# Will this change to a Trainium2 kernel pass its check?

The kernel runs 3 model parts in a row (dcn, ernie, nllbd) on the 8 cores of one Trainium2 chip. It is written with Tile and Bass and kept as a source tree under src/, which a build step joins into one file. The check builds it, runs it in the instruction-level simulator with the race detector on, and compares the outputs with a reference. The source before the change passes.

## The change

~~~diff
--- a/src/ernie/plan.py
+++ b/src/ernie/plan.py
@@ -74,7 +74,7 @@
     at = lambda kb: B_WORK + int(kb * KB)
     return blocks(
         (at(0), ("sq_yB", "a_o", "a_o", [128, 8, 512], BF)),
-        (at(0), ("shareB", "n_self", "n_mlp", [128, 8, 8, 64], BF)),
+        (at(0), *((f"shareB{i}", "n_self", "n_mlp", [128, 8, 4, 64], BF) for i in range(2))),
         (
             at(8),
             ("rstdB", "a_o", "a_mlp", [128, 512], F32),
@@ -82,7 +82,7 @@
             *((f"rawB{i}", "a_o", "a_mlp", [128, 512], BF) for i in range(3)),
             ("prodB", "a_o", "a_mlp", [128, 2, 512], BF),
         ),
-        (at(8), ("partsB", "n_self", "end", [128, 8, 512], BF)),
+        (at(8), *((f"partsB{i}", "n_self", "end", [128, 8, 256], BF) for i in range(2))),
         (
             at(21),
             ("qB", "a_qkv", "n_self", [128, 2, 512], BF),
--- a/src/ernie/share.py
+++ b/src/ernie/share.py
@@ -11,16 +11,12 @@
                 s.done(ready, out)
         s.done(ready, k[weight], act)
 def evacuate(k, w, chunks, banks):
-    share, T, n = k["share" + w.name], w.tokens, 512 // w.tokens
-    with k.section(f"share {w.name}{chunks[0]}", w.chain) as s:
-        for i in range(0, len(chunks), n):
-            bank, c = k.bank(banks[i // n]), chunks[i]
-            out = share[:, :, c : c + n, :].rearrange("p r c t -> p c r t")
-            source = bank[:, :].rearrange("p (c r t) -> p c r t", c=n, r=8)
-            if i // n % 2:
-                done = s.ACT.mark(k.nc.scalar.copy(out, source))
-            else:
-                done = s.DVE.mark(k.nc.vector.tensor_copy(out, source))
+    half, at = chunks[0] // 4, chunks[0] % 4
+    share = k[f"shareB{half}"]
+    with k.section(f"share B{chunks[0]}", w.chain) as s:
+        for i, bank in enumerate(k.bank(b) for b in banks):
+            out, source = share[:, :, at + i, :], bank.rearrange("p (r t) -> p r t", r=8)
+            done = s.ACT.mark(k.nc.scalar.copy(out, source)) if i else s.DVE.mark(k.nc.vector.tensor_copy(out, source))
             s.done(done, bank, share)
 def all_of(k, w, name, weight, act, banks):
     share, T = k["share" + w.name], w.tokens
--- a/src/ernie/tokens.py
+++ b/src/ernie/tokens.py
@@ -7,10 +7,13 @@
 F = mybir.ActivationFunctionType
 def sum_parts(k, w, s, bank):
     warm(k, bank, 3)
-    for r in range(8):
-        mm = k.nc.tensor.matmul(bank[:, : 8 * w.own], lhsT=k["ident"][:, :], rhs=k["parts" + w.name][:, r, :], start=r == 0, stop=r == 7)
-    ready = s.PE.mark(mm)
-    s.done(ready, k["parts" + w.name])
+    names = ["partsA"] if w.name == "A" else ["partsB0", "partsB1"]
+    n = 8 * w.own // len(names)
+    for i, name in enumerate(names):
+        for r in range(8):
+            mm = k.nc.tensor.matmul(bank[:, i * n : i * n + n], lhsT=k["ident"][:, :], rhs=k[name][:, r, :], start=r == 0, stop=r == 7)
+        ready = s.PE.mark(mm)
+        s.done(ready, k[name])
     s.wait(k.dve, ready)
     return bank[:, : 8 * w.own].rearrange("p (c t) -> p c t", c=8)
 def out_residual(k, w, bank):
--- a/src/ernie/wave_b.py
+++ b/src/ernie/wave_b.py
@@ -37,7 +37,10 @@
             share.products(k, B, name, weight, k[act], (2 * i, 2 * i + 1), banks(i))
         if i:
             share.evacuate(k, B, (2 * i - 2, 2 * i - 1), banks(i - 1))
-    return {f"{prefix}{i}": lambda i=i: product(i) for i in range(5)} | opening(exchange.swap, k, "partsB", lambda: heads(k["shareB"]), prefix)
+    pieces = {f"{prefix}{i}": lambda i=i: product(i) for i in range(5)}
+    for half, label in enumerate("xy"):
+        pieces |= opening(exchange.swap, k, f"partsB{half}", lambda half=half: heads(k[f"shareB{half}"]), prefix + label)
+    return pieces
 def residual(k):
     pieces = {"x1": lambda: tokens.out_residual(k, B, k.bank(2)), "h2": lambda: tokens.out_norm(k, B, k.bank(2))}
     return pieces | opening(exchange.gather, k, "h2_allB", lambda: flat(k["h2B"]), "h")
--- a/src/schedule.py
+++ b/src/schedule.py
@@ -88,7 +88,7 @@
     with exchange.gather(k, mixed, "a1") as send:
         attend.attend(k, "self", k["n_k"], [k["n_v"][:, :]], 96, b_v, (0, 1), True, lambda: beside("s10"))
         send(k["n_mix"][:, :])
-    beside("open_o o0 o1 o2 o3 o4 send_o rA3")
+    beside("open_ox o0 o1 o2 send_ox open_oy o3 o4 send_oy rA3")
     state.project(k, "xn0", "xn1", "n_o", (0, 1))
     state.centred(k, "xn1", 0)
     k.at("n_cross")
@@ -113,7 +113,7 @@
     with exchange.gather(k, root, "a0") as send:
         nllbd_mlp.finish(k, (0, 1))
         send(k["y2rows"][:, :])
-    beside("open_d d0 d1 d2 d3 d4 send_d")
+    beside("open_dx d0 d1 d2 send_dx open_dy d3 d4 send_dy")
     nllbd_mlp.order(k)
     k.sp.dma_start(k.outs[2][:, :], k["y2out"][:, :])
     k.at("b_o")
~~~

## Review

The diff splits shareB and partsB into halves and opens two swaps where wave_b.py opened one. This look starts at the wave_b.py hunk: how do product, opening, heads and banks order the halves, and which banks does each product use?

~~~text
$ cat -n src/ernie/wave_b.py | sed -n '1,75p'
1	from src.common import exchange
2	from src.common.views import flat, heads, own_tokens
3	from src.dcn import output
4	from src.ernie import attend_b, mlp, project, share, tokens
5	from src.ernie.config import A, B
6	def projections(k, rank):
7	    def scales():
8	        own_tokens(k, rank, B)
9	        project.scales(k, B, k.bank(3))
10	    def chunk(c):
11	        if c < 4:
12	            project.chunk_product(k, B, c, k.bank(4 + c))
13	        if 0 < c < 4:
14	            project.chunk_swap(k, B, c - 1, k.bank(3 + c))
15	        if c > 1:
16	            project.chunk_turn(k, B, c - 2, k.bank(2 + c))
17	    def last():
18	        project.chunk_turn(k, B, 3, k.bank(7))
19	        chunk(4)
20	        project.values(k, B, k.bank(3))
21	    return {"scales": scales, "turns": last} | {f"p{c}": lambda c=c: chunk(c) for c in range(4)}
22	def attention(k):
23	    return {f"s{n}": lambda n=n: attend_b.piece(k, B, n) for n in range(attend_b.PIECES)}
24	def opening(kind, k, dst, src, prefix):
25	    held = {}
26	    def enter():
27	        held["context"] = kind(k, k[dst][:, :, :], "b")
28	        held["send"] = held["context"].__enter__()
29	    def leave():
30	        held["send"](src())
31	        held["context"].__exit__(None, None, None)
32	    return {f"open {prefix}": enter, f"send {prefix}": leave}
33	def shared(k, prefix, name, weight, act):
34	    banks = lambda i: (4, 5) if i % 2 == 0 else (6, 7)
35	    def product(i):
36	        if i < 4:
37	            share.products(k, B, name, weight, k[act], (2 * i, 2 * i + 1), banks(i))
38	        if i:
39	            share.evacuate(k, B, (2 * i - 2, 2 * i - 1), banks(i - 1))
40	    return {f"{prefix}{i}": lambda i=i: product(i) for i in range(5)} | opening(exchange.swap, k, "partsB", lambda: heads(k["shareB"]), prefix)
41	def residual(k):
42	    pieces = {"x1": lambda: tokens.out_residual(k, B, k.bank(2)), "h2": lambda: tokens.out_norm(k, B, k.bank(2))}
43	    return pieces | opening(exchange.gather, k, "h2_allB", lambda: flat(k["h2B"]), "h")
44	def feed_forward(k):
45	    banks = lambda m: (k.bank(4), k.bank(5)) if m % 2 == 0 else (k.bank(6), k.bank(7))
46	    pieces = {}
47	    for m in range(3):
48	        pieces[f"g{m}"] = lambda m=m: mlp.products(k, B, m, banks(m)[0], None)
49	        pieces[f"u{m}"] = lambda m=m: mlp.products(k, B, m, None, banks(m)[1])
50	        pieces[f"a{m}"] = lambda m=m: mlp.activate(k, B, m, *banks(m))
51	    return pieces
52	def rows_of_y0(k):
53	    one = lambda wave, pair: lambda: output.rows_of(k, wave, pair, k.bank(3), pair % 2, "side")
54	    return {f"r{wave.name}{pair}": one(wave, pair) for wave in (A, B) for pair in range(4)}
55	def last(k):
56	    tokens.down_residual(k, B, k.bank(2))
57	    tokens.rows(k, B, k.bank(2))
58	def pieces(k, rank):
59	    out = projections(k, rank) | attention(k) | shared(k, "o", "mix W_o B", "w_o", "mixB") | residual(k)
60	    return out | rows_of_y0(k) | feed_forward(k) | shared(k, "d", "hid W_down B", "w_down", "hidB") | {"y1": lambda: last(k)}
~~~

wave_b.py lines 35-39 evacuate chunks 0-3 by o2 and 4-7 in o3 and o4, banks 4/5 alternating with 6/7; line 40 hands exchange.swap to opening, which opens it on stream "b" (line 27). From that call: which buffers, semaphores and counts does a swap use, and do they allow two swaps in a row?

~~~text
$ cat -n src/common/exchange.py | sed -n '1,80p'
1	from contextlib import contextmanager
2	from concourse import mybir
3	from concourse.replica_groups import CoreAddress, get_dma_mask_from_physical, logical_to_physical_core_id
4	from concourse.tile import Entry
5	GROUP = [list(range(8))]
6	ARMS = 128
7	POOL, SP = mybir.EngineType.Pool, mybir.EngineType.SP
8	def rank_of(arm):
9	    return arm.logical % 8
10	def route(arm, rank):
11	    here = arm.pa.phys
12	    there = logical_to_physical_core_id(arm.logical - rank_of(arm) + rank)
13	    to, mask = CoreAddress.from_physical(there), get_dma_mask_from_physical(here, there)
14	    return dict(pid=to.pnc, routing_id=to.rid, dma_engine_mask=mask), bin(mask).count("1")
15	def entry(hearers):
16	    table = {}
17	    for core in range(ARMS):
18	        here, chip = logical_to_physical_core_id(core), core - core % 8
19	        row = []
20	        for rank in hearers(core % 8):
21	            there = logical_to_physical_core_id(chip + rank)
22	            mask = get_dma_mask_from_physical(here, there)
23	            row.append((there, (mask & -mask).bit_length() - 1))
24	        table[here] = tuple(row)
25	    return Entry(first=tuple(table[here] for here in range(ARMS)))
26	@contextmanager
27	def opened(k, dst, stream, send, entry=None):
28	    outs = dst if isinstance(dst, list) else [dst]
29	    with k.tc.collective(entry=entry, replica_groups=GROUP, shared_outs=outs, sems=1, stream=stream) as cc:
30	        yield lambda src: send(cc, dst, src)
31	def pair(k, dst, stream="pair"):
32	    def send(cc, dst, src):
33	        (arrived,) = cc.sems
34	        for arm in k.tc.SwitchCoreId([POOL], n=ARMS):
35	            to, engines = route(arm, rank_of(arm) ^ 1)
36	            cc.remote_dma(dst, src, remote_sem=arrived, **to)
37	        cc.wait_inc(arrived, engines, acquire=[dst])
38	    return opened(k, dst, stream, send, entry(lambda rank: [rank ^ 1]))
39	def broadcast(cc, dst, src, **pattern):
40	    (arrived,) = cc.sems
41	    cc.wait_inc(arrived, cc.remote_dma_broadcast_einops(dst, src, remote_sem=arrived, **pattern), acquire=[dst])
42	def gather(k, dst, stream):
43	    return opened(k, dst, stream, lambda cc, dst, src: broadcast(cc, dst, src, repeat="R p f -> S p R f"))
44	def swap(k, dst, stream):
45	    return opened(k, dst, stream, lambda cc, dst, src: broadcast(cc, dst, src, rearrange="R p S f -> S p R f"))
46	def to_root(k, dsts, stream, slot=lambda dst, r: dst[r]):
47	    def send(cc, dsts, sources):
48	        (arrived,) = cc.sems
49	        for arm in k.tc.SwitchCoreId([POOL], n=ARMS):
50	            to, _ = route(arm, 0)
51	            for dst, src in zip(dsts, sources):
52	                cc.remote_dma(slot(dst, rank_of(arm)), src, remote_sem=arrived, **to)
53	            if rank_of(arm) == 0:
54	                total = len(dsts) * sum(bin(get_dma_mask_from_physical(logical_to_physical_core_id(arm.logical + r), arm.pa.phys)).count("1") for r in range(8))
55	                cc.wait_inc(arrived, total, acquire=dsts)
56	    return opened(k, dsts, stream, send, entry(lambda rank: range(1, 8) if rank == 0 else []))
57	def on_root(k):
58	    for arm in k.tc.SwitchCoreId([SP], n=ARMS):
59	        if rank_of(arm) == 0:
60	            yield arm
~~~

exchange.py lines 26-30 and 39-45: a swap takes one semaphore on its stream, broadcasts into dst and announces the counted arrivals with wait_inc, dst in acquire. The plan hunk re-places the halves, so: what offsets and lifetimes do the blocks around shareB0, shareB1, partsB0 and partsB1 have?

~~~text
$ cat -n src/ernie/plan.py | sed -n '50,125p'
50	        (
51	            at(12),
52	            ("pA", "a_attn", "a_attn", [128, 768], BF),
53	            ("pTA", "a_attn", "a_attn", [128, 768], BF),
54	            ("statA", "a_attn", "a_attn", [128, 2, 4], F32),
55	            ("mixA", "a_attn", "a_attn", [128, 2, 256], BF),
56	        ),
57	        (
58	            at(17),
59	            ("shareA", "a_attn", "a_mlp", [128, 8, 8, 32], BF),
60	            ("sqA", "a_o", "a_o", [128, 8, 32], BF),
61	            ("rA", "a_o", "a_o", [128, 32], F32),
62	            ("h2A", "a_o", "a_o", [128, 8, 32], BF),
63	            *((f"{n}A{i}", "a_mlp", "a_mlp", [128, 256], F32) for n in ("th", "g") for i in range(2)),
64	            ("hidA", "a_mlp", "a_mlp", [128, 3, 256], BF),
65	        ),
66	        (
67	            at(30),
68	            ("y1A", "a_down", "b_o", [128, 8, 32], BF),
69	            ("odd", "a_down", "a_down", [128, 8, 16], BF),
70	            ("rows1A", "a_down", "b_o", [32, 1024], BF),
71	        ),
72	    )
73	def wave_b():
74	    at = lambda kb: B_WORK + int(kb * KB)
75	    return blocks(
76	        (at(0), ("sq_yB", "a_o", "a_o", [128, 8, 512], BF)),
77	        (at(0), ("shareB", "n_self", "n_mlp", [128, 8, 8, 64], BF)),
78	        (
79	            at(8),
80	            ("rstdB", "a_o", "a_mlp", [128, 512], F32),
81	            ("csB", "a_o", "a_mlp", [128, 2, 512], BF),
82	            *((f"rawB{i}", "a_o", "a_mlp", [128, 512], BF) for i in range(3)),
83	            ("prodB", "a_o", "a_mlp", [128, 2, 512], BF),
84	        ),
85	        (at(8), ("partsB", "n_self", "end", [128, 8, 512], BF)),
86	        (
87	            at(21),
88	            ("qB", "a_qkv", "n_self", [128, 2, 512], BF),
89	            ("kB", "a_qkv", "n_self", [128, 512], BF),
90	            ("vTB", "a_o", "a_mlp", [128, 512], BF),
91	            ("vB", "a_qkv", "n_self", [128, 4, 128], BF),
92	            ("x0B", "a_o", "n_cross", [128, 8, 64], BF),
93	            *((name, "a_mlp", "n_self", [128, 768], BF) for name in ("pB0", "pB1", "pB2", "pTB0", "pTB1")),
94	            *((f"statB{i}", "a_mlp", "n_self", [128, 2], F32) for i in range(3)),
95	            ("mixB", "a_mlp", "n_self", [128, 2, 512], BF),
96	        ),
97	        (
98	            at(36),
99	            ("h2_allB", "n_cross", "n_mlp", [128, 8, 512], BF),
100	            ("x1B", "n_cross", "end", [128, 8, 64], F32),
101	            ("sqB", "n_cross", "n_cross", [128, 8, 64], BF),
102	            ("rB", "n_cross", "n_cross", [128, 64], F32),
103	        ),
104	        (
105	            at(21),
106	            ("h2B", "n_cross", "n_cross", [128, 8, 64], BF),
107	        ),
108	        (at(27), *((f"{n}B{i}", "n_mlp", "n_mlp", [128, 512], F32) for n in ("th", "g") for i in range(2))),
109	        (at(22), ("hidB", "n_cross", "n_mlp", [128, 3, 512], BF)),
110	        (at(16), ("y1B", "end", "end", [128, 8, 64], BF), ("rows1B", "end", "end", [64, 1024], BF)),
111	    )
112	def plan():
113	    return weights() | wave_a() | wave_b()
~~~

plan.py lines 77 and 85 hold 8 KB each at KB 0 and KB 8, and each half takes 4096 bytes, so the totals stay. The tokens.py hunk changes the reader sum_parts: in which column order do out_residual and down_residual read the PSUM bank it fills, and who waits for it?

~~~text
$ cat -n src/ernie/tokens.py | sed -n '1,70p'
1	from concourse import mybir
2	from src.common import norm
3	from src.common.arena import BF
4	from src.common.warm import warm
5	from src.dcn.output import by_feature, in_order
6	ADD, MUL = mybir.AluOpType.add, mybir.AluOpType.mult
7	F = mybir.ActivationFunctionType
8	def sum_parts(k, w, s, bank):
9	    warm(k, bank, 3)
10	    for r in range(8):
11	        mm = k.nc.tensor.matmul(bank[:, : 8 * w.own], lhsT=k["ident"][:, :], rhs=k["parts" + w.name][:, r, :], start=r == 0, stop=r == 7)
12	    ready = s.PE.mark(mm)
13	    s.done(ready, k["parts" + w.name])
14	    s.wait(k.dve, ready)
15	    return bank[:, : 8 * w.own].rearrange("p (c t) -> p c t", c=8)
16	def out_residual(k, w, bank):
17	    nc, x0, x1, sq = k.nc, k["x0" + w.name], k["x1" + w.name], k["sq" + w.name]
18	    with k.section(f"x1 {w.name}", w.chain, ["ident"]) as s:
19	        wide = sum_parts(k, w, s, bank)
20	        added = s.DVE.mark(nc.vector.tensor_tensor(x1[:, :, :], wide, x0[:, :, :], ADD))
21	        s.wait(k.act, added)
22	        squared = s.ACT.mark(nc.scalar.activation(sq[:, :, :], x1[:, :, :], F.Square))
23	        s.done(added, bank, x0)
24	        s.done(squared, sq, x1)
25	def out_norm(k, w, stat):
26	    nc, n, x1, sq, h2, r = k.nc, w.own, k["x1" + w.name], k["sq" + w.name], k["h2" + w.name], k["r" + w.name]
27	    with k.section(f"h2 {w.name}", w.chain, ["mean1024", "eps6"]) as s:
28	        summed = norm.mean(k, s, stat[:, :n], lambda c: sq[:, c, :])
29	        ln, exp = norm.rsqrt(k, s, r[:, :], stat[:, :n], "eps6", summed)
30	        s.wait(k.dve, exp)
31	        scaled = s.DVE.mark(nc.vector.tensor_tensor(h2[:, :, :], x1[:, :, :], norm.widen(r[:, :], 8), MUL))
32	        s.done(summed, sq)
33	        s.done(ln, stat)
34	        s.done(scaled, x1, h2, r)
35	def down_residual(k, w, bank):
36	    nc, x1, y1 = k.nc, k["x1" + w.name], k["y1" + w.name]
37	    with k.section(f"y1 {w.name}", w.chain, ["ident"]) as s:
38	        wide = sum_parts(k, w, s, bank)
39	        if w.name == "A":
40	            odd = s.DVE.mark(nc.vector.tensor_tensor(k["odd"][:, :, :], wide[:, :, 1::2], x1[:, :, 1::2], ADD))
41	            s.done(odd, k["odd"])
42	        added = s.DVE.mark(nc.vector.tensor_tensor(y1[:, :, :], wide, x1[:, :, :], ADD))
43	        s.done(added, bank, x1, y1)
44	def rows(k, w, bank):
45	    nc, n, y1, out = k.nc, w.own, k["y1" + w.name], k["rows1" + w.name]
46	    with k.section(f"y1 rows {w.name}", w.chain, ["ident"]) as s:
47	        turned = bank.bitcast(BF)
48	        for c in range(8):
49	            t = nc.tensor.transpose(turned[:n, c * 128 : c * 128 + 128], y1[:, c, :], k["ident"][:, :])
50	        ready = s.PE.mark(t)
51	        s.wait(k.act, ready)
52	        copied = s.ACT.mark(nc.scalar.copy(by_feature(out[:, :]), in_order(turned[:n, :])))
53	        s.done(ready, y1)
54	        s.done(copied, bank, out)
~~~

plan.py lines 77 and 85 also show the lifetimes n_self to n_mlp and n_self to end. The share.py hunk drops the chunk loop of evacuate: what layout and which banks does share.products write, so that one bank per chunk and (r t) columns can be checked?

~~~text
$ cat -n src/ernie/share.py | sed -n '1,45p'
1	from src.common.layout import chunk_columns
2	def products(k, w, name, weight, act, chunks, banks):
3	    T, n = w.tokens, 512 // w.tokens
4	    with k.section(name, w.chain) as s:
5	        for i, c in enumerate(chunks):
6	            out = k.bank(banks[i // n])[:, i % n * T : i % n * T + T]
7	            for kk in range(act.shape[1]):
8	                mm = k.nc.tensor.matmul(out, lhsT=k[weight][:, kk, chunk_columns(c)], rhs=act[:, kk, :], start=kk == 0, stop=kk == act.shape[1] - 1)
9	            if i % n == n - 1:
10	                ready = s.PE.mark(mm)
11	                s.done(ready, out)
12	        s.done(ready, k[weight], act)
13	def evacuate(k, w, chunks, banks):
14	    share, T, n = k["share" + w.name], w.tokens, 512 // w.tokens
15	    with k.section(f"share {w.name}{chunks[0]}", w.chain) as s:
16	        for i in range(0, len(chunks), n):
17	            bank, c = k.bank(banks[i // n]), chunks[i]
18	            out = share[:, :, c : c + n, :].rearrange("p r c t -> p c r t")
19	            source = bank[:, :].rearrange("p (c r t) -> p c r t", c=n, r=8)
20	            if i // n % 2:
21	                done = s.ACT.mark(k.nc.scalar.copy(out, source))
22	            else:
23	                done = s.DVE.mark(k.nc.vector.tensor_copy(out, source))
24	            s.done(done, bank, share)
25	def all_of(k, w, name, weight, act, banks):
26	    share, T = k["share" + w.name], w.tokens
27	    last, read = {}, {}
28	    with k.section(name, w.chain) as s:
29	        for b in range(4):
30	            bank = k.bank(banks[b])
31	            if banks[b] in read:
32	                s.wait(k.pe, read[banks[b]])
33	            for j in range(2):
34	                c = 2 * b + j
35	                for kk in range(act.shape[1]):
36	                    mm = k.nc.tensor.matmul(bank[:, j * T : j * T + T], lhsT=k[weight][:, kk, chunk_columns(c)], rhs=act[:, kk, :], start=kk == 0, stop=kk == act.shape[1] - 1)
37	            ready = s.PE.mark(mm)
38	            engine, line, copy = (k.act, s.ACT, k.nc.scalar.copy) if b % 2 else (k.dve, s.DVE, k.nc.vector.tensor_copy)
39	            s.wait(engine, ready)
40	            out = share[:, :, 2 * b : 2 * b + 2, :].rearrange("p r c t -> p c r t")
41	            done = line.mark(copy(out, bank.rearrange("p (c r t) -> p c r t", c=2, r=8)))
42	            read[banks[b]] = last[line.name] = done
43	        for mark in last.values():
44	            s.done(mark, share)
45	        for b, mark in read.items():
~~~

plan.py lines 77 and 85 give no order of the pieces. The schedule.py hunks do: where do the halves open and send among the other collectives, the sum of the parts and the last pieces of wave B?

~~~text
$ cat -n src/schedule.py | sed -n '50,128p'
50	        send(heads(k["shareA"]))
51	    k.at("a_e")
52	    root0 = k.nc.dram_tensor("root0", [8, 64, 512], BF)
53	    with exchange.to_root(k, [root0[:, :, :]], "r0") as send:
54	        output.rows_of_e(k, k.bank(4))
55	        send([k["rowsE"][:, :]])
56	    k.at("a_o")
57	    beside("p0 scales p1 rA0")
58	    with exchange.gather(k, k["h2_allA"][:, :, :], "a0") as send:
59	        tokens.out_residual(k, A, k.bank(0))
60	        beside("p2")
61	        tokens.out_norm(k, A, k.bank(1))
62	        send(flat(k["h2A"]))
63	    k.at("a_mlp")
64	    beside("fg p3 turns")
65	    with exchange.swap(k, k["partsA"][:, :, :], "a1") as send:
66	        for m in range(3):
67	            both = k.bank(m)
68	            mlp.products(k, A, m, both[:, :256], both[:, 256:])
69	            mlp.activate(k, A, m, both[:, :256], both[:, 256:])
70	        k.act.preload_act_table_set(TABLES)
71	        share.all_of(k, A, "hid W_down A", "w_down", k["hidA"], (3, 0, 1, 2))
72	        send(heads(k["shareA"]))
73	    k.at("a_down")
74	    beside("fq s0 s1 s2 s3 rA1")
75	    with exchange.gather(k, k["x3_all"][:, :, :], "a0") as send:
76	        tokens.down_residual(k, A, k.bank(0))
77	        send(flat(k["odd"]))
78	    beside("s4 s5 s6 s7 rA2")
79	    return root0
80	def nllbd(k, beside, root0):
81	    mixed, b_v = k["n_mix_all"][:, :, :], k["n_bias"][:, V : V + 1]
82	    k.at("n_self")
83	    state.start(k)
84	    state.centred(k, "xn0", 0, gathered=True)
85	    beside("s8 s9")
86	    attend.own(k, (0, 1, 3))
87	    state.add_bias(k, "xn0", "nllbd_b_o")
88	    with exchange.gather(k, mixed, "a1") as send:
89	        attend.attend(k, "self", k["n_k"], [k["n_v"][:, :]], 96, b_v, (0, 1), True, lambda: beside("s10"))
90	        send(k["n_mix"][:, :])
91	    beside("open_o o0 o1 o2 o3 o4 send_o rA3")
92	    state.project(k, "xn0", "xn1", "n_o", (0, 1))
93	    state.centred(k, "xn1", 0)
94	    k.at("n_cross")
95	    beside("fc")
96	    attend.cross_query(k, (3, 1))
97	    state.add_bias(k, "xn1", "nllbd_b_co")
98	    values = [k["n_cv"][:, i, :] for i in range(3)]
99	    with exchange.gather(k, mixed, "a0") as send:
100	        attend.attend(k, "cross", k["n_ck"], values, 384, k.column["nllbd_b_cv"], (0, 1), False, lambda: beside("x1 rB0"))
101	        send(k["n_mix"][:, :])
102	    beside("open_h h2 send_h fu rB1")
103	    state.project(k, "xn1", "xn0", "n_co", (0, 1))
104	    k.at("n_mlp")
105	    state.centred(k, "xn0", 0)
106	    with exchange.swap(k, k["n_parts"][:, :, :], "a1") as send:
107	        nllbd_mlp.up(k, (0, 3, 1))
108	        state.add_bias(k, "xn0", "nllbd_b_down")
109	        nllbd_mlp.share(k, "xn0", (0, 1))
110	        send(k["n_part"][:, :, :])
111	    beside("g0 u0 g1 a0 u1 g2 a1 u2 a2")
112	    root = k["root2"][:, :, :]
113	    with exchange.gather(k, root, "a0") as send:
114	        nllbd_mlp.finish(k, (0, 1))
115	        send(k["y2rows"][:, :])
116	    beside("open_d d0 d1 d2 d3 d4 send_d")
117	    nllbd_mlp.order(k)
118	    k.sp.dma_start(k.outs[2][:, :], k["y2out"][:, :])
119	    k.at("b_o")
120	    root1 = k.nc.dram_tensor("root1A", [8, 32, 1024], BF)
121	    with exchange.to_root(k, [root1[:, :, :]], "r1a") as send:
122	        tokens.rows(k, A, k.bank(1))
123	        send([k["rows1A"][:, :]])
124	    beside("rB2 rB3")
125	    for _ in exchange.on_root(k):
126	        output.store_e(k, root0)
127	        k.sp.dma_start(k.outs[1][0:256, :].rearrange("(r t) f -> r t f", r=8), root1[:, :, :])
128	    k.at("end")
~~~

Lines 9-15 of tokens.py and the diff keep (c t) order; schedule.py lines 91 and 116 open x, send x, then open y on lane "b". Among the hazards are a reused stream semaphore and remote writes into partsB0 or partsB1 before sum_parts reads. Where does the library define collective, stream, sems, shared_outs and wait_inc?

~~~text
$ grep -rnE 'def (collective|wait_inc|remote_dma|remote_dma_broadcast_einops|.*[Ss]tream.*)\b|shared_outs|class .*(Collective|Stream|Entry)' lib/concourse
(library or docs, not printed)
~~~

The list points to lib/concourse/tile.py line 159 for Entry, 603 for TileCollectiveContext, 692 for shared_outs and 727 for wait_inc, but its 40-line limit left the collective method unseen. From that class: what does entry guarantee for shared outputs, and when may a stream's semaphores be reused?

~~~text
$ cat -n lib/concourse/tile.py | sed -n '603,682p'
(library or docs, not printed)
~~~

By tile.py lines 611-615 a ready signal is held back until its own slots, the slots of the preceding collective of the same token and, on trn2, certain older slots that wait_inc has named in the meantime have reached the arrivals announced on them up to then, settled slots excepted. By lines 618-621 successive collectives with the same groups, stream and alternate_barrier_sems share the token. Both swaps use the same groups and stream, and exchange.py line 29 sets no alternate_barrier_sems; a swap has no entry, and exchange.py settles none. That guards the semaphore hazard. What a ready signal demands of shared outputs is not in those lines. The attributes from line 683: do they make a second swap's sender wait for readers of the half on every core?

~~~text
$ cat -n lib/concourse/tile.py | sed -n '683,762p'
(library or docs, not printed)
~~~

tile.py lines 727-754 say that this core's later accesses to the acquire buffers wait for the arrivals, and that a marker on a semaphore that is not a kept one executes nothing unless block_collective is set. Lines 683-762 did not say whether a ready signal waits for readers of shared outputs. share.py and tokens.py work in sections: where are section, done, at, heads and beside defined, and which other lines name the old tiles?

~~~text
$ grep -rnE 'def (section|done|mark|wait|at|bank|heads|beside|blocks|lane|__getitem__|touch|warm)\b|"(share|parts)|chain|class |"ox|side\[' src
src/ernie/tokens.py:11:        mm = k.nc.tensor.matmul(bank[:, : 8 * w.own], lhsT=k["ident"][:, :], rhs=k["parts" + w.name][:, r, :], start=r == 0, stop=r == 7)
src/ernie/tokens.py:13:    s.done(ready, k["parts" + w.name])
src/ernie/tokens.py:18:    with k.section(f"x1 {w.name}", w.chain, ["ident"]) as s:
src/ernie/tokens.py:27:    with k.section(f"h2 {w.name}", w.chain, ["mean1024", "eps6"]) as s:
src/ernie/tokens.py:37:    with k.section(f"y1 {w.name}", w.chain, ["ident"]) as s:
src/ernie/tokens.py:46:    with k.section(f"y1 rows {w.name}", w.chain, ["ident"]) as s:
src/ernie/config.py:17:class Wave:
src/ernie/config.py:19:    chain: str
src/ernie/attend_a.py:7:    with k.section("softmax A", w.chain, ["ident", "causal"]) as s:
src/ernie/attend_a.py:38:    with k.section("mix A", w.chain, ["ident"]) as s:
src/ernie/mlp.py:13:    with k.section(f"gate and up {w.name}{m}", w.chain, ["ident"] * first) as s:
src/ernie/mlp.py:21:    with k.section(f"silu {w.name}{m}", w.chain) as s:
src/ernie/project.py:16:    with k.section(f"scales {w.name}", w.chain, ["mean1024", "eps6", "ident"]) as s:
src/ernie/project.py:48:    with k.section("project A", w.chain, ["turn"]) as s:
src/ernie/project.py:84:    with k.section(f"project B{chunk}", w.chain) as s:
src/ernie/project.py:88:    with k.section(f"swap B{chunk}", w.chain, ["turn"]) as s:
src/ernie/project.py:96:    with k.section(f"turn B{chunk}", w.chain) as s:
src/ernie/project.py:110:    with k.section(f"values {w.name}", w.chain, ["ident"]) as s:
src/ernie/wave_b.py:40:    return {f"{prefix}{i}": lambda i=i: product(i) for i in range(5)} | opening(exchange.swap, k, "partsB", lambda: heads(k["shareB"]), prefix)
src/ernie/plan.py:38:            ("partsA", "a_attn", "a_down", [128, 8, 256], BF),
src/ernie/plan.py:59:            ("shareA", "a_attn", "a_mlp", [128, 8, 8, 32], BF),
src/ernie/plan.py:77:        (at(0), ("shareB", "n_self", "n_mlp", [128, 8, 8, 64], BF)),
src/ernie/plan.py:85:        (at(8), ("partsB", "n_self", "end", [128, 8, 512], BF)),
src/ernie/weights.py:20:def fold(k, names, gain, chain="side"):
src/ernie/weights.py:21:    with k.section(f"fold {names[0]}", chain, ["v0_cols"]) as s:
src/ernie/share.py:4:    with k.section(name, w.chain) as s:
src/ernie/share.py:14:    share, T, n = k["share" + w.name], w.tokens, 512 // w.tokens
src/ernie/share.py:15:    with k.section(f"share {w.name}{chunks[0]}", w.chain) as s:
src/ernie/share.py:26:    share, T = k["share" + w.name], w.tokens
src/ernie/share.py:28:    with k.section(name, w.chain) as s:
src/ernie/attend_b.py:28:    with k.section(f"attend B{n}", w.chain, reads) as s:
src/schedule.py:47:    with exchange.swap(k, k["partsA"][:, :, :], "a1") as send:
src/schedule.py:50:        send(heads(k["shareA"]))
src/schedule.py:65:    with exchange.swap(k, k["partsA"][:, :, :], "a1") as send:
src/schedule.py:72:        send(heads(k["shareA"]))
src/schedule.py:156:        def beside(names):
src/dcn/output.py:40:def rows_of(k, wave, pair, bank, slot, chain):
src/dcn/output.py:42:    with k.section(f"rows {wave.name}{pair}", chain, ["ident"]) as s:
src/dcn/flow.py:3:class Flow:
src/dcn/flow.py:8:    def wait(self, engine, *names):
(64 lines in all)
~~~

The list stopped at 40 of 64 lines before any definition of section, done, at, heads or blocks; schedule.py line 156 holds beside, and the listed lines show old names where the diff edits them. The narrower question: where do those definitions lie, who calls evacuate and sum_parts, and how are piece names split?

~~~text
$ grep -rnE 'def (section|done|mark|at|heads|blocks|beside|bank|flat|opens|closes|settle|__exit__|__enter__)\b|evacuate\(|sum_parts\(|all_of\(|\.split\(|return .*rearrange|tile_critical|add_dep' src
src/ernie/tokens.py:8:def sum_parts(k, w, s, bank):
src/ernie/tokens.py:15:    return bank[:, : 8 * w.own].rearrange("p (c t) -> p c t", c=8)
src/ernie/tokens.py:19:        wide = sum_parts(k, w, s, bank)
src/ernie/tokens.py:38:        wide = sum_parts(k, w, s, bank)
src/ernie/tables.py:4:    return [(rows, [(rows[:, i, :, :], k.ins[key].rearrange("(j p) e -> p j e", p=128)) for i, key in enumerate(("ernie_cos", "ernie_sin"))])]
src/ernie/project.py:11:    return ap.rearrange("p (q n) -> p q n", q=4)
src/ernie/wave_b.py:39:            share.evacuate(k, B, (2 * i - 2, 2 * i - 1), banks(i - 1))
src/ernie/share.py:13:def evacuate(k, w, chunks, banks):
src/ernie/share.py:25:def all_of(k, w, name, weight, act, banks):
src/nllbd/memory.py:8:    return rows, [(rows[:, :, :], k.ins["nllbd_mem"].rearrange("(i p) f -> p i f", p=128))]
src/schedule.py:17:STAGES = "start dcn a_qkv a_attn a_e a_o a_mlp a_down n_self n_cross n_mlp b_o b_mlp b_down end".split()
src/schedule.py:49:        share.all_of(k, A, "mix W_o A", "w_o", k["mixA"], (0, 1, 2, 3))
src/schedule.py:71:        share.all_of(k, A, "hid W_down A", "w_down", k["hidA"], (3, 0, 1, 2))
src/schedule.py:156:        def beside(names):
src/schedule.py:157:            for name in names.split():
src/dcn/output.py:22:    return t.rearrange("t (h c p) -> t h p c", c=4, p=128)
src/dcn/output.py:24:    return t.rearrange("t (h p c) -> t h p c", p=128, c=4)
src/common/arena.py:19:    def at(self, stage):
src/common/arena.py:45:    def bank(self, i):
src/common/arena.py:56:def blocks(*all_blocks):
src/common/order.py:5:    def mark(self, inst, by=1):
src/common/order.py:15:    def __enter__(self):
src/common/order.py:17:        self.critical = self.k.tc.tile_critical(name=self.name, done=self.listed)
src/common/order.py:25:    def done(self, mark, *tensors):
src/common/order.py:29:    def __exit__(self, *failure):
src/common/layout.py:5:    return [(slice(4 * h, 4 * h + 4), w[512 * h : 512 * h + 512, :].rearrange("(p c) m -> p c m", c=4)) for h in range(w.shape[0] // 512)]
src/common/layout.py:7:    return w.rearrange("(k p) m -> p k m", p=128)
src/common/exchange.py:45:    return opened(k, dst, stream, lambda cc, dst, src: broadcast(cc, dst, src, rearrange="R p S f -> S p R f"))
src/common/views.py:2:def flat(t):
src/common/views.py:3:    return t[:, :, :].rearrange("p a b -> p (a b)")
src/common/views.py:4:def heads(t):
src/common/views.py:5:    return t[:, :, :, :].rearrange("p a b c -> p a (b c)")
src/common/kernel.py:11:    def section(self, name, chain="main", reads=()):
src/common/kernel.py:15:    def at(self, stage):
src/common/kernel.py:17:    def bank(self, i):
src/build.py:31:            out |= {(a.asname or a.name).split(".")[0] for a in n.names}
src/build.py:50:            ours = isinstance(n, ast.ImportFrom) and (n.level or (n.module or "").split(".")[0] == "src")
src/build.py:51:            ours = ours or isinstance(n, ast.Import) and any(a.name.split(".")[0] == "src" for a in n.names)
src/build.py:101:                    short = (a.asname or a.name).split(".")[0]
src/build.py:111:            line = self.text.split("\n")[n.lineno - 1].encode()
(41 lines in all)
~~~

The hits place mark, done and the tile_critical section in src/common/order.py lines 5-29; schedule.py lines 49 and 71 show wave A using all_of, and wave_b.py line 39 calls evacuate. The last open point on sum_parts and evacuate is the mark rule: how does a section count two PE marks and release two named tensors, and what happens at entry and exit?

~~~text
$ cat -n src/common/order.py | sed -n '1,60p'
1	ENGINES = ("pe", "act", "dve", "pool", "sp")
2	class Line:
3	    def __init__(self, tc, name):
4	        self.name, self.sem, self.count = name, tc.alloc_semaphore(name), 0
5	    def mark(self, inst, by=1):
6	        inst.then_inc(self.sem, by)
7	        self.count += by
8	        return self, self.count
9	class Section:
10	    def __init__(self, k, name, lines, reads):
11	        self.k, self.name, self.lines, self.reads = k, name, lines, reads
12	        self.listed, self.waited = {}, {}
13	        for engine in ENGINES:
14	            setattr(self, engine.upper(), lines[engine])
15	    def __enter__(self):
16	        assert not any(line.count for line in self.k.every_line), "sections do not nest"
17	        self.critical = self.k.tc.tile_critical(name=self.name, done=self.listed)
18	        self.critical.__enter__()
19	        return self
20	    def wait(self, engine, mark):
21	        line, value = mark
22	        if self.waited.get((id(engine), line.name), 0) < value:
23	            self.waited[id(engine), line.name] = value
24	            engine.wait_ge(line.sem, value)
25	    def done(self, mark, *tensors):
26	        line, value = mark
27	        whole = [getattr(t, "tensor", t).ap() for t in tensors]
28	        self.listed.setdefault((line.sem, value), []).extend(whole)
29	    def __exit__(self, *failure):
30	        for line in self.k.every_line:
31	            if line.count:
32	                self.listed.setdefault((line.sem, line.count), []).extend((self.k[t] if isinstance(t, str) else t).ap() for t in self.reads)
33	                line.count = 0
34	        return self.critical.__exit__(*failure)
~~~

order.py lines 5-34 show marks counted per engine line, tensors listed under their own (semaphore, count), and counts reset at exit. So partsB0 is listed under the first PE mark and partsB1 under the second. Still unread: the ready signal's treatment of shared-output readers, tile_critical and arena.py. Does the changed kernel run clean and match the reference?

## Verdict

1. The change splits shareB and partsB into halves, and one swap into two on stream "b".
2. Memory: shareB0/1 take 2 x 4*8*64*2 = 8192 bytes at KB 0, partsB0/1 take 2 x 8*256*2 = 8192 at KB 8 (plan.py 77, 85). Bytes and lifetimes stay; y1B starts at KB 16 (line 110). The packing inside blocks was not read.
3. Source completeness: wave_b.py 35-39 evacuates chunks 0-3 by o2, 4-7 by o4; the new sends follow those pieces, for d likewise. Each evacuate lists its half under the marks of both its copies, DVE and ACT.
4. Semaphore: by tile.py 611-621 the second ready signal waits for the first swap's announced arrivals, as both swaps use the same groups and stream, without an entry or alternate_barrier_sems, and exchange.py settles none. Each core sends x before that signal, so no cycle appears among the lines read.
5. Values: PSUM columns 0-255 are chunks 0-3 and 256-511 chunks 4-7, matching the (c t) view in tokens.py 15. Starting a second group in one bank resembles share.py 33-36.
6. Marks: by order.py 5-28 partsB0 is listed under the first PE mark and partsB1 under the second; DVE waits for the later.
7. Weightiest: remote d writes into halves that sum_parts of x1 still reads elsewhere. x1 precedes open_dx (schedule.py 100, 116), and the ready signal likely waits for readers, as for partsB before; that code, tile_critical and arena.py were not read, so this stays open, weighed as small. It comes out as passing.

Forecast: passes.

## The check

~~~text
tile_stack_dcn_ernie_nllbd.py: 42 modules, 1980 lines
Relative error of output 0 in the simulator: 2.633e-03
Relative error of output 1 in the simulator: 4.375e-03
Relative error of output 2 in the simulator: 5.530e-03
1 passed
~~~

## What the pass rests on

The run printed 1 passed with relative errors 2.633e-03, 4.375e-03 and 5.530e-03, so it ran clean and matched; it showed no cause. The split rests on sending shareB0 after o2 evacuates chunks 2 and 3 (wave_b.py 38-39). Where does the library report uninitialized or conflicting reads, and do the printed lines tie it to remote DMA sources?

~~~text
$ grep -rnE 'potentially conflicting|uninitialized (read|SBUF|memory|bytes)|def .*(check_read|read_check|uninit)|class .*Uninit' lib/concourse/bass_interp.py
(nothing)
~~~

bass_interp.py holds no line matching those words, so it did not show where such reads are reported. The same question over all of lib/concourse with wider words: which file reports a read of unwritten or another tensor's bytes, and does it name DMA or broadcast reads?

~~~text
$ grep -rnE 'conflicting with|[Uu]ninitialized' lib/concourse
(library or docs, not printed)
~~~

The list points to timeline_sim.py 176 and bass_interp_rust.pyi 453, where check_uninitialized_reads is on by default; it did not show whether broadcast sources are covered. The patch moves send_ox one piece earlier, before o2 evacuates chunks 2 and 3 of shareB0. Does the check report the read of those bytes, and by which message?

The safety of the split rests on the position of send_ox behind o2 in schedule.py. In wave_b.py lines 35-39 piece o1 evacuates chunks 0 and 1, and piece o2 evacuates chunks 2 and 3, so shareB0 is whole after o2 and not before. With send_ox ahead of o2, the broadcast takes all 4 chunks of shareB0 while chunks 2 and 3 are unwritten in that tile. Tile would likely order the later evacuation behind the send, so the kernel should fail with a bad read of those bytes and not with a race.

~~~diff
--- a/src/schedule.py
+++ b/src/schedule.py
@@ -88,7 +88,7 @@
     with exchange.gather(k, mixed, "a1") as send:
         attend.attend(k, "self", k["n_k"], [k["n_v"][:, :]], 96, b_v, (0, 1), True, lambda: beside("s10"))
         send(k["n_mix"][:, :])
-    beside("open_ox o0 o1 o2 send_ox open_oy o3 o4 send_oy rA3")
+    beside("open_ox o0 o1 send_ox o2 open_oy o3 o4 send_oy rA3")
     state.project(k, "xn0", "xn1", "n_o", (0, 1))
     state.centred(k, "xn1", 0)
     k.at("n_cross")
~~~

Bad read: the simulator likely stops at the broadcast of shareB0, reporting bytes of chunks 2 and 3 as uninitialized or as potentially conflicting with another tensor, likely sq_yB, which plan.py places at the same offset.

~~~text
tile_stack_dcn_ernie_nllbd.py: 42 modules, 1980 lines
E   concourse.bass_interp.WorkerFailure: Worker process crashed during simulation: 1 (exit code 1), 3 (exit code 1), 4 (exit code 1), 7 (exit code 1), 8 (exit code 1)
E   Worker 1 raised RuntimeError: Attempt to read data for sbuf tensor timed_kernel/shareB0_4568 (id: 155) accessed memory that's potentially conflicting with
E     - timed_kernel/sq_yB_3651 (debug: Some(OpDebugInfo(OpDebugInfoData { op_name: None, tensorizer_id: None, filename: Some("tile_stack_dcn_ernie_nllbd.py"), lineno: Some(92), bass_funcname: Some("common_arena__Arena.__getitem__"), kernel_name: Some("test_tile_stack_dcn_ernie_nllbd:timed_kernel"), 
E    [len(self.mem_ids) = 180]
E   caused by RuntimeError: in instruction I-4575: OpDebugInfo(OpDebugInfoData { op_name: None, tensorizer_id: None, filename: Some("tile_stack_dcn_ernie_nllbd.py"), lineno: Some(321), bass_funcname: Some("common_exchange__broadcast"), kernel_name: Some("test_tile_stack_dcn_ernie_nllbd:timed_kernel"), 
E   (The other workers' errors are in this exception's `raised`, and on stderr.)
1 failed
~~~

## Why

In the changed src/schedule.py, send_ox follows o0, o1 and o2. By src/ernie/wave_b.py, o1 evacuates chunks 0 and 1 and o2 chunks 2 and 3, so in piece order shareB0 is whole before its send; send_oy follows o3 and o4 likewise for shareB1. The changed kernel passed. Moving only send_ox ahead of o2 made worker 1 stop in the broadcast: its read of shareB0 was potentially conflicting with sq_yB, which src/ernie/plan.py places at the same offset. That run bears out this one position; the runs do not isolate send_oy, the d sends, the split of partsB or the semaphores. In the source before the change and in the version that passed, each wave B share tile was sent after the pieces that evacuate all its chunks; sending shareB0 one piece earlier failed.

Read before the verdict: src/ernie/wave_b.py:1-75, src/common/exchange.py:1-80, src/ernie/plan.py:50-125, src/ernie/tokens.py:1-70, src/ernie/share.py:1-45, src/schedule.py:50-128, lib/concourse/tile.py:603-682, lib/concourse/tile.py:683-762, src/common/order.py:1-60.
